# Will this change to a Trainium2 kernel pass its check?

The kernel runs 3 model parts in a row (ast, owsm, falcon3) on the 8 cores of one Trainium2 chip. It is written with Tile and Bass and kept as a source tree under src/, which a build step joins into one file. The check builds it, runs it in the instruction-level simulator with the race detector on, and compares the outputs with a reference. The source before the change passes.

## The change

~~~diff
--- a/src/ast/config.py
+++ b/src/ast/config.py
@@ -1,8 +1,8 @@
 LAYERS, D, KT, FF = 2, 768, 6, 3072
 Q, HALF = 320, 40
 Q_TILES = ((0, 107), (107, 107), (214, 106))
-LOADS = [("a0up5", "a1up0"), ("a1down4", "out0")]
-EXCHANGES = ["gather_a0", "scatter_a0", "gather_a1", "scatter_a1", "y0"]
+LOADS = [("a0up5", "a1oB"), ("a1down2", "out0")]
+EXCHANGES = ["gather_a0a", "gather_a0b", "scatter_a0", "gather_a1a", "gather_a1b", "scatter_a1", "y0"]
 TURN_BANKS, OUT_BANKS, BACK_BANKS, UP_BANKS, BIAS_BANK, WARM_BANK = (4, 5), (0, 1), (4, 5), (2, 3, 6, 7), 7, 6
-WARM_NORM, WARM_GATHER, WARM_SCATTER, WARM_FEED = 10, (7, 13), 6, 5
+WARM_NORM, WARM_GATHER, WARM_SCATTER, WARM_FEED = 10, (6, 11), 6, 5
 
--- a/src/ast/norm.py
+++ b/src/ast/norm.py
@@ -12,15 +12,16 @@
     root = norm.moments(s, 2, halves[-1][1])
     halves = norm.turn(s, TURN_BANKS, KT, norm.centre(s, x, D, root))
     s.free.take(s.dve, s.act, of=["xmine"])
-    marks = []
+    got = []
     for i, (ps, mark) in enumerate(halves):
-        out = a["xmine"][:, 240 * i:240 * i + 240].rearrange("p (k t) -> p k t", t=T)
+        c = slice(240 * i, 240 * i + 240)
         line, copy = ((s.dve, nc.vector.tensor_copy), (s.act, nc.scalar.copy))[i]
         line.wait(mark)
-        marks.append(line.step(copy(out, ps)))
-        s.free.give(TURN_BANKS[i], marks[i])
-    got, sent = s.exchange.gather(f"gather_a{l}", a["hall"][:], a["xmine"][:, 0:KT * T], "R p f -> S p R f", marks)
-    s.free.give("xmine", sent)
+        copied = line.step(copy(a["xmine"][:, c].rearrange("p (k t) -> p k t", t=T), ps))
+        s.free.give(TURN_BANKS[i], copied)
+        arrival, sent = s.exchange.gather(f"gather_a{l}" + "ab"[i], a["hall"][:, :, c], a["xmine"][:, c], "R p f -> S p R f", [copied])
+        s.free.give("xmine", sent)
+        got.append(arrival)
     return got
 def feed_forward(s, l, halves):
     nc, x = s.nc, s.a["x"][0:T, 0:D]
--- a/src/ast/project.py
+++ b/src/ast/project.py
@@ -21,39 +21,44 @@
     nc, a, pe, w = s.nc, s.a, s.pe, s.stream.get(f"a{l}qkv")
     hall = a["hall"][:].rearrange("p c (k t) -> p c k t", k=KT)
     warm.keep(s, WARM_BANK, WARM_GATHER[l])
-    pe.wait(folded, got)
     half = bass.ds((s.core(pe) % 2) * HALF, HALF)
-    def chain(bank, lo, rhs):
-        s.free.take(pe, of=[bank])
-        for k in range(KT):
-            mm = nc.tensor.matmul(a.bank(bank, Q), w[:, k, lo:lo + 128], rhs(k), start=k == 0, stop=k == KT - 1)
-        return pe.step(mm)
-    def keys(banks, lo):
-        return [chain(b, lo, lambda k: hall[:, 4 * i:4 * i + 4, k, :]) for i, b in enumerate(banks)][-1]
-    def queries(bank, lo):
-        return chain(bank, lo, lambda k: hall[:, :, k, half])
+    def keys(i):
+        return lambda k: hall[:, 4 * i:4 * i + 4, k, :]
+    products = [(b, lo, rhs) for lo, q, (k0, k1, qb) in ((192, 0, (0, 1, 2)), (320, 128, (4, 5, 3))) for b, lo, rhs in
+                ((k0, lo, keys(0)), (k1, lo, keys(1)), (qb, q, lambda k: hall[:, :, k, half]))]
+    s.free.take(pe, of=[b for b, _, _ in products])
+    pe.wait(folded)
+    done = {}
+    for h in range(2):
+        pe.wait(got[h])
+        for b, lo, rhs in products:
+            for k in range(3 * h, 3 * h + 3):
+                mm = nc.tensor.matmul(a.bank(b, Q), w[:, k, lo:lo + 128], rhs(k), start=k == 0, stop=k == KT - 1)
+            if h:
+                done[b] = pe.step(mm)
     marks = []
-    for block, c, lo, kb, qb in ((0, KA, 192, (0, 1), 2), (1, KB, 320, (4, 5), 3)):
+    for block, c, kb, qb in ((0, KA, (0, 1), 2), (1, KB, (4, 5), 3)):
         n = (128, 64)[block]
-        s.act.wait(keys(kb, lo), biases)
+        s.act.wait(done[kb[1]], biases)
         out = a["kt"][0:n, block, :].rearrange("p (i c) -> p i c", i=2)
         copied = s.act.step(nc.scalar.activation(out, a.bank(kb[0], Q, 2)[0:n], ACT.Identity, bias=bias(s, c, slice(0, n))))
         for b in kb:
             s.free.give(b, copied)
-        s.dve.wait(queries(qb, 128 * block), biases)
+        s.dve.wait(done[qb], biases)
         for h in range(2 - block):
             rows = slice(64 * h, 64 * h + 64)
             out = a["qt"][rows, block, Q * h:Q * h + Q]
-            done = s.dve.step(nc.vector.tensor_scalar(out, a.bank(qb, Q)[rows], bias(s, (QA, QB)[block], rows), 0.125, ALU.add, ALU.mult))
-        marks.append((copied, done))
-        s.free.give(qb, done)
+            mark = s.dve.step(nc.vector.tensor_scalar(out, a.bank(qb, Q)[rows], bias(s, (QA, QB)[block], rows), 0.125, ALU.add, ALU.mult))
+        marks.append((copied, mark))
+        s.free.give(qb, mark)
     return marks
 def relay(s, got):
     nc, a = s.nc, s.a
-    s.pool.wait(got)
-    for i in range(2):
-        src = a["hall"][:, 4 * i:4 * i + 4].rearrange("p c (k t) -> p k c t", k=KT)
-        mark = s.pool.step(nc.gpsimd.tensor_copy(a["hallk"][:].rearrange("p k (c t) -> p k c t", c=C)[:, :, 4 * i:4 * i + 4], src))
+    for h in range(2):
+        s.pool.wait(got[h])
+        for i in range(2):
+            src = a["hall"][:, 4 * i:4 * i + 4].rearrange("p c (k t) -> p k c t", k=KT)[:, 3 * h:3 * h + 3]
+            mark = s.pool.step(nc.gpsimd.tensor_copy(a["hallk"][:, 3 * h:3 * h + 3].rearrange("p k (c t) -> p k c t", c=C)[:, :, 4 * i:4 * i + 4], src))
     return mark
 class Values:
     def __init__(self, s, l, relayed):
--- a/src/owsm/config.py
+++ b/src/owsm/config.py
@@ -2,7 +2,7 @@
 TAPS, MERGE_TAPS = 5, 3
 WIN, EDGE = 82, 3
 LOADS = ("mup0", "up1")
-EXCHANGES = ["gather_o", "edges", "scatter_o"]
+EXCHANGES = ["gather_oa", "gather_ob", "edges", "scatter_o"]
 TURN_BANKS, UNIT_BANKS, GATE_BANKS, UNIT_TURN_BANKS, BIAS_BANK = (4, 5), (2, 3), (0, 1), (6, 7), 7
 CONV_BANKS, LOC_BANKS, ATT_BANKS, MERGE_BANKS = (0, 1), (2, 3), (4, 5), ((6, 7), (0, 1))
 FLIP_BANKS = (2, 3)
--- a/src/owsm/norm.py
+++ b/src/owsm/norm.py
@@ -19,14 +19,15 @@
     root = norm.moments(s, 4, halves[-1][1])
     halves = norm.turn(s, TURN_BANKS, XT, norm.centre(s, y, 128 * XT, root))
     s.free.take(s.dve, s.act, of=["xmine"])
-    copied = []
+    copied, got = [], []
     for i, (ps, mark) in enumerate(halves):
-        out = a["xmine"][:, 240 * i:240 * i + 240].rearrange("p (k t) -> p k t", t=T)
+        c = slice(240 * i, 240 * i + 240)
         line, copy = ((s.dve, nc.vector.tensor_copy), (s.act, nc.scalar.copy))[i]
         line.wait(mark)
-        copied.append(line.step(copy(out, ps)))
-    got, sent = s.exchange.gather("gather_o", a["hall"][:], a["xmine"][:, 0:XT * T], "R p f -> S p R f", copied)
-    s.free.give("xmine", sent)
+        copied.append(line.step(copy(a["xmine"][:, c].rearrange("p (k t) -> p k t", t=T), ps)))
+        arrival, sent = s.exchange.gather("gather_o" + "ab"[i], a["hall"][:, :, c], a["xmine"][:, c], "R p f -> S p R f", [copied[i]])
+        s.free.give("xmine", sent)
+        got.append(arrival)
     marks = [None, None]
     for half, line in ((0, s.dve), (1, s.act)):
         line.wait(halves[half][1], copied[0], copied[1])
--- a/src/owsm/project.py
+++ b/src/owsm/project.py
@@ -25,14 +25,17 @@
 def keys_and_queries(s, got, folded, biases, cleared):
     nc, a, pe, w = s.nc, s.a, s.pe, s.stream.get("oqkv")
     hall = a["hall"][:].rearrange("p c (k t) -> p c k t", k=XT)
-    pe.wait(folded, got)
+    products = [(b, n, i) for n, banks in ((K, (0, 1)), (Q, (2, 3))) for i, b in enumerate(banks)]
+    s.free.take(pe, of=[b for b, _, _ in products])
+    pe.wait(folded)
     done = {}
-    for n, banks in ((K, (0, 1)), (Q, (2, 3))):
-        for i, b in enumerate(banks):
-            s.free.take(pe, of=[b])
-            for k in range(XT):
+    for h in range(2):
+        pe.wait(got[h])
+        for b, n, i in products:
+            for k in range(3 * h, 3 * h + 3):
                 mm = nc.tensor.matmul(a.bank(b, 320), w[:, n, k, :], hall[:, 4 * i:4 * i + 4, k, :], start=k == 0, stop=k == XT - 1)
-        done[n] = pe.step(mm)
+            if h:
+                done[n] = pe.step(mm)
     s.act.wait(done[K], biases)
     out = a["kt"][:, 0, :].rearrange("p (i c) -> p i c", i=2)
     keys = s.act.step(nc.scalar.activation(out, a.bank(0, 320, 2), ACT.Identity, bias=a["biases"][:, K:K + 1]))
@@ -46,10 +49,11 @@
     return keys, queries
 def relay(s, got):
     nc, a = s.nc, s.a
-    s.pool.wait(got)
-    for i in range(2):
-        src = a["hall"][:, 4 * i:4 * i + 4].rearrange("p c (k t) -> p k c t", k=XT)
-        mark = s.pool.step(nc.gpsimd.tensor_copy(a["hallk"][:].rearrange("p k (c t) -> p k c t", c=C)[:, :, 4 * i:4 * i + 4], src))
+    for h in range(2):
+        s.pool.wait(got[h])
+        for i in range(2):
+            src = a["hall"][:, 4 * i:4 * i + 4].rearrange("p c (k t) -> p k c t", k=XT)[:, 3 * h:3 * h + 3]
+            mark = s.pool.step(nc.gpsimd.tensor_copy(a["hallk"][:, 3 * h:3 * h + 3].rearrange("p k (c t) -> p k c t", c=C)[:, :, 4 * i:4 * i + 4], src))
     return mark
 class Values:
     def __init__(self, s, relayed):
~~~

## Review

The change splits the gathers of hall into two halves and adds exchange names. Where are the exchange, the free list and the names EXCHANGES and LOADS defined and used?

~~~text
$ grep -rnE 'EXCHANGES|LOADS|class |def gather|def scatter|xmine|hallk?"' src
src/schedule.py:22:class Result:
src/schedule.py:64:    names = ast_config.EXCHANGES + owsm_config.EXCHANGES + falcon_config.EXCHANGES
src/schedule.py:65:    shared = [a[n][:] for n in ("hall", "recv", "edges", "fall", "fgot", "fout")] + [y0.rows[:, :], y1.rows[:, :]]
src/common/tokens.py:4:class Product:
src/common/arena.py:19:    ("xhat", [P, 1024], BF), ("xmine", [P, 8 * T], BF), ("hmine", [P, 8, T], BF), ("yt", [P, 8, T], BF), ("hall", [P, C, 6 * T], BF), ("send", [P, 672], BF),
src/common/arena.py:23:    ("hallk", [P, 6, C * T], BF), ("qt", [P, 2, 640], BF), ("kt", [P, 2, 640], BF), ("v", [P, 5, 192], BF), ("prob", [P, 3, 640], BF), ("probt", [P, 2, 5, P], BF),
src/common/arena.py:34:    plan([("fall", [P, C, 8 * T], BF), ("fh", [P, 16, 96], BF), ("fsilu", [P, 2, 384], F32), ("fhid", [P, 8, 96], BF)], ATTEND["hallk"][0]),
src/common/arena.py:42:class Arena:
src/common/stream.py:4:class Piece:
src/common/stream.py:11:class Stream:
src/common/order.py:1:class Line:
src/common/order.py:15:class Loads:
src/common/order.py:23:class Arrival:
src/common/order.py:29:class Credits:
src/common/state.py:3:class State:
src/common/vectors.py:3:class Rows:
src/common/vectors.py:23:class Columns:
src/common/attention.py:4:class Tile:
src/common/attention.py:7:class Pipeline:
src/common/exchange.py:3:class Exchange:
src/common/exchange.py:13:    def gather(self, name, out, in_, pattern, after):
src/common/exchange.py:15:    def scatter(self, name, out, in_, pattern, after):
src/owsm/norm.py:21:    s.free.take(s.dve, s.act, of=["xmine"])
src/owsm/norm.py:24:        out = a["xmine"][:, 240 * i:240 * i + 240].rearrange("p (k t) -> p k t", t=T)
src/owsm/norm.py:28:    got, sent = s.exchange.gather("gather_o", a["hall"][:], a["xmine"][:, 0:XT * T], "R p f -> S p R f", copied)
src/owsm/norm.py:29:    s.free.give("xmine", sent)
src/owsm/config.py:4:LOADS = ("mup0", "up1")
src/owsm/config.py:5:EXCHANGES = ["gather_o", "edges", "scatter_o"]
src/owsm/edges.py:12:def gather(s, ready, cleared):
src/owsm/layer.py:2:from src.owsm.config import LOADS
src/owsm/layer.py:10:    s.stream.allow(LOADS[0], unit_marks[0])
src/owsm/layer.py:20:    s.stream.allow(LOADS[1], s.exchange.left("scatter_o"))
src/owsm/project.py:27:    hall = a["hall"][:].rearrange("p c (k t) -> p c k t", k=XT)
src/owsm/project.py:51:        src = a["hall"][:, 4 * i:4 * i + 4].rearrange("p c (k t) -> p k c t", k=XT)
src/owsm/project.py:52:        mark = s.pool.step(nc.gpsimd.tensor_copy(a["hallk"][:].rearrange("p k (c t) -> p k c t", c=C)[:, :, 4 * i:4 * i + 4], src))
src/owsm/project.py:54:class Values:
src/owsm/project.py:66:                mm = nc.tensor.matmul(out, a["hallk"][:, k, t:t + 128], w[:, V, k, :], start=False, stop=k == XT - 1)
src/ast/norm.py:14:    s.free.take(s.dve, s.act, of=["xmine"])
src/ast/norm.py:17:        out = a["xmine"][:, 240 * i:240 * i + 240].rearrange("p (k t) -> p k t", t=T)
src/ast/norm.py:22:    got, sent = s.exchange.gather(f"gather_a{l}", a["hall"][:], a["xmine"][:, 0:KT * T], "R p f -> S p R f", marks)
(58 lines in all)
~~~

The grep put the Exchange class in src/common/exchange.py, with gather at line 13, and Line, Arrival and Credits in src/common/order.py. How does an exchange allot semaphores and arrival counts for a name?

~~~text
$ cat -n src/common/exchange.py | sed -n '1,60p'
1	from src.common.order import Arrival
2	CORES = [list(range(8))]
3	class Exchange:
4	    def __init__(self, s, handle, names):
5	        self.s, self.cc = s, handle
6	        self.got = {n: Arrival(handle.sems[2 * i]) for i, n in enumerate(names)}
7	        self.sent = {n: Arrival(handle.sems[2 * i + 1]) for i, n in enumerate(names)}
8	    def _send(self, name, out, in_, after, how):
9	        nc, got, sent = self.s.nc, self.got[name], self.sent[name]
10	        self.s.pool.wait(*after)
11	        inc = self.cc.remote_dma_broadcast_einops(out, in_, remote_sem=got.handle, local_sem=sent.handle, **how)
12	        return got.add(inc), sent.add(nc.gpsimd.remote_dma_broadcast_local_sem_inc)
13	    def gather(self, name, out, in_, pattern, after):
14	        return self._send(name, out, in_, after, {"repeat": pattern})
15	    def scatter(self, name, out, in_, pattern, after):
16	        return self._send(name, out, in_, after, {"rearrange": pattern})
17	    def left(self, name):
18	        return self.sent[name], self.sent[name].n
19	    def settle(self):
20	        self.s.pool.wait(*[(e, e.n) for e in (*self.sent.values(), *self.got.values()) if e.n])
~~~

The grep put Line, Loads, Arrival and Credits in src/common/order.py at lines 1, 15, 23 and 29. How do wait, take and give keep their marks, and does give replace or add?

~~~text
$ cat -n src/common/order.py | sed -n '1,70p'
1	class Line:
2	    def __init__(self, tc, eng, name):
3	        self.eng, self.sem, self.n, self.seen = eng, tc.alloc_semaphore(name), 0, {}
4	    def step(self, inst):
5	        inst.then_inc(self.sem, 1)
6	        self.n += 1
7	        return self, self.n
8	    def last(self):
9	        return self, self.n
10	    def wait(self, *marks):
11	        for by, n in marks:
12	            if n > self.seen.get(by, 0):
13	                self.eng.wait_ge(by.sem, n)
14	                self.seen[by] = n
15	class Loads:
16	    def __init__(self, tc, name):
17	        self.sem, self.n = tc.alloc_semaphore(name), 0
18	    def start(self, dma):
19	        dma.then_inc(self.sem, 16)
20	        self.n += 16
21	    def all(self):
22	        return self, self.n
23	class Arrival:
24	    def __init__(self, handle):
25	        self.handle, self.sem, self.n = handle, handle.sem, 0
26	    def add(self, n):
27	        self.n += n
28	        return self, self.n
29	class Credits:
30	    def __init__(self):
31	        self.users = {}
32	    def take(self, *lines, of):
33	        for name in of:
34	            marks = self.users.pop(name, ())
35	            for line in lines:
36	                line.wait(*marks)
37	    def give(self, name, *marks):
38	        self.users[name] = [*self.users.get(name, ()), *marks]
~~~

The grep showed schedule.py line 64 joining the EXCHANGES lists of three configs and line 65 listing shared tensors. How do the names become semaphores, and in which order do the phases run?

~~~text
$ cat -n src/schedule.py | sed -n '1,80p'
1	from src.ast import config as ast_config
2	from src.ast import layer as ast_layer
3	from src.ast import norm as ast_norm
4	from src.ast import plan as ast_plan
5	from src.common import setup
6	from src.common.arena import BF, T
7	from src.common.exchange import CORES, Exchange
8	from src.common.section import section
9	from src.common.state import State
10	from src.common.stream import Stream
11	from src.falcon3 import config as falcon_config
12	from src.falcon3 import down, hidden
13	from src.falcon3 import norm as falcon_norm
14	from src.falcon3 import plan as falcon_plan
15	from src.owsm import config as owsm_config
16	from src.owsm import edges
17	from src.owsm import layer as owsm_layer
18	from src.owsm import norm as owsm_norm
19	from src.owsm import plan as owsm_plan
20	from src.owsm import positions
21	from src.owsm import taps
22	class Result:
23	    def __init__(self, s, name, width):
24	        self.s, self.name, self.width = s, name, width
25	        self.rows, self.home = s.nc.dram_tensor(name, [640, width], BF, addr_space="Shared"), s.tc.alloc_semaphore(name + "_home")
26	    def send(self, after):
27	        self.got, gone = self.s.exchange.gather(self.name, self.rows[:, :], self.s.a["y_bf"][0:T, 0:self.width], "R t d -> S (R t) d", after)
28	        self.s.free.give("y_bf", gone)
29	    def arrive(self):
30	        self.s.pool.wait(self.got)
31	        self.s.nc.gpsimd.drain().then_inc(self.home, 1)
32	    def done(self):
33	        return self.home, 1, [self.rows[:, :]]
34	    def store(self, out):
35	        s = self.s
36	        s.nc.sync.dma_start(out=out[:, :], in_=self.rows[:, :], max_dma_last_dim=2048, cond=s.core(s.sp) == 0)
37	def ast(s):
38	    x, loaded = s.a["y_bf"], setup.begin(s)
39	    halves = [(loaded, ast_norm.stats(s, x)(b, loaded)) for b in range(2)]
40	    clean, made, hankel = [], [], []
41	    def columns():
42	        for i, c in enumerate(s.cols[1:]):
43	            c.turn(s.ident, ast_config.TURN_BANKS[i])
44	        clean.append(edges.clear(s))
45	    def first():
46	        setup.rest(s)
47	        hankel.append(positions.load(s))
48	    def diagonals(l):
49	        made.append(taps.build(s, l, ast_config.LAYERS))
50	    def bias():
51	        s.toeplitz = positions.flip(s, hankel[0])
52	    def nothing():
53	        pass
54	    for l in range(ast_config.LAYERS):
55	        others = [bias if l else first, nothing if l else columns, lambda: diagonals(l)]
56	        each = owsm_norm.stats(s) if l == ast_config.LAYERS - 1 else ast_norm.stats(s, s.a["x"])
57	        halves = ast_layer.run(s, l, x, halves, others, each)
58	        x = s.a["x"]
59	    return halves, made[-1], clean[0]
60	def run(tc, ins, outs):
61	    s = State(tc, ins, outs)
62	    nc, a = s.nc, s.a
63	    y0, y1 = Result(s, "y0", 768), Result(s, "y1", 1024)
64	    names = ast_config.EXCHANGES + owsm_config.EXCHANGES + falcon_config.EXCHANGES
65	    shared = [a[n][:] for n in ("hall", "recv", "edges", "fall", "fgot", "fout")] + [y0.rows[:, :], y1.rows[:, :]]
66	    with nc.allow_low_precision("bf16 matmul operands"), tc.collective(replica_groups=CORES, shared_outs=shared, sems=2 * len(names)) as handle:
67	        s.exchange = Exchange(s, handle, names)
68	        pieces = ast_plan.pieces(ins) + owsm_plan.pieces(ins) + falcon_plan.pieces(ins)
69	        s.stream = Stream(tc, s.sp, s.pe, a.touch, pieces)
70	        with section(s, "ast"):
71	            mark, made, clean = ast(s)
72	        with section(s, "owsm", [y0.done()]):
73	            marks = owsm_layer.attention(s, mark, clean, y0)
74	        y0.store(outs[0])
75	        with section(s, "branches"):
76	            mark = owsm_layer.branches(s, *marks, made)
77	        with section(s, "hidden", [y1.done()]):
78	            got = falcon_norm.send(s, mark)
79	            y1.send([got])
80	            hid = hidden.run(s, falcon_norm.gain(s, got))
~~~

These lines showed that each exchange name owns two semaphores, that pool waits before each send, that give appends marks, and that sems is twice the length of names. Who consumes got in an ast layer, and what stands around it?

~~~text
$ cat -n src/ast/layer.py | sed -n '1,60p'
1	from src.ast import attend, feed, norm, output, project
2	from src.ast.config import LOADS
3	def run(s, l, x, halves, others, each):
4	    got = norm.attention(s, l, x, halves)
5	    others[0]()
6	    folded, biases = project.prepare(s, l)
7	    s.stream.allow(LOADS[l][0], s.pe.last())
8	    ready = project.keys_and_queries(s, l, got, folded, biases)
9	    arrived = attend.run(s, l, ready, project.relay(s, got))
10	    s.stream.allow(LOADS[l][1], s.exchange.left(f"scatter_a{l}"))
11	    others[1]()
12	    out = output.run(s, l, arrived)
13	    return feed.run(s, l, out, others[2], each)
~~~

The schedule lines showed ast layers running first, then owsm, and a Stream built from the pieces of three plans. How does Stream place pieces, what does allow do with the LOADS names, and which waits guard a load?

~~~text
$ cat -n src/common/stream.py | sed -n '1,60p'
1	from src.common import arena
2	from src.common.order import Loads
3	LANES, SHORT = 3, 2048
4	class Piece:
5	    def __init__(self, name, shape, parts, late=False):
6	        self.name, self.shape, self.parts, self.late = name, shape, parts, late
7	        self.bytes = arena.size(shape, arena.BF)
8	def by_rows(name, src):
9	    k = src.shape[0] // 128
10	    return Piece(name, [128, k, src.shape[1]], [((slice(None), j), src[128 * j:128 * j + 128, :]) for j in range(k)])
11	class Stream:
12	    def __init__(self, tc, sp, pe, touch, pieces):
13	        self.nc, self.sp, self.pe, self.touch, self.pieces = tc.nc, sp, pe, touch, pieces
14	        self.lanes = [Loads(tc, f"lane{i}") for i in range(LANES)]
15	        self.index = {p.name: i for i, p in enumerate(pieces)}
16	        self.next, self.limit, self.gates, self.marks, self.used, self.tile, self.landed = 0, 0, {}, {}, [], {}, {}
17	        at, live = arena.RING, []
18	        for i, p in enumerate(pieces):
19	            if at + p.bytes > arena.END:
20	                at = arena.RING
21	            p.at, at = at, at + p.bytes
22	            p.need = max((j + 1 for j, q in live if q.at < p.at + p.bytes and p.at < q.at + q.bytes), default=0)
23	            live = [(j, q) for j, q in live if j >= p.need] + [(i, p)]
24	    def allow(self, last, *marks):
25	        self.gates[self.limit] = marks
26	        self.limit = self.index[last] + 1
27	        self.run()
28	    def run(self):
29	        while self.next < self.limit and self.pieces[self.next].need <= len(self.used):
30	            p, lane = self.pieces[self.next], self.lanes[self.next % LANES]
31	            self.sp.wait(lane.all(), *self.gates.pop(self.next, ()), *self.used[p.need - 1:p.need] if p.need else ())
32	            t = self.tile[p.name] = self.touch(self.nc.alloc_sbuf_tensor_at("w_" + p.name, p.shape, arena.BF, offset=p.at))
33	            for where, src in p.parts:
34	                lane.start(self.nc.sync.dma_start(out=t[where], in_=src, max_dma_last_dim=SHORT))
35	            self.landed[p.name] = lane.all()
36	            self.next += 1
37	    def get(self, name, *lines):
38	        for line in lines or (self.pe,):
39	            line.wait(self.landed[name])
40	        return self.touch(self.tile[name])
41	    def done(self, name, mark):
42	        last = self.index[name]
43	        for i in range(len(self.used), last + 1):
44	            if i == last or not self.pieces[i].late:
45	                self.marks.setdefault(i, mark)
46	        while len(self.used) in self.marks:
47	            self.used.append(max([self.marks[len(self.used)], *self.used[-1:]], key=lambda m: m[1]))
48	        self.run()
~~~

The diff changes two LOADS entries of ast, a1up0 and a1down4, to a1oB and a1down2, and the schedule lines showed pieces coming from the ast plan. Do those piece names exist?

~~~text
$ cat -n src/ast/plan.py | sed -n '1,60p'
1	from src.ast.config import D, FF, KT, LAYERS
2	from src.common.stream import Piece, by_rows
3	ALL = slice(None)
4	def pieces(ins):
5	    out = []
6	    for l in range(LAYERS):
7	        parts = [((ALL, ALL, slice(192 * i, 192 * i + 192)), ins["ast_w_" + n][l].rearrange("(k p) n -> p k n", p=128)) for i, n in enumerate("qkv")]
8	        out.append(Piece(f"a{l}qkv", [128, KT, 576], parts))
9	        wo = ins["ast_w_o"][l].rearrange("(g r) n -> r g n", g=4)
10	        out.append(Piece(f"a{l}oA", [128, 4, D], [((ALL, g), wo[0:128, g]) for g in range(4)]))
11	        out.append(Piece(f"a{l}oB", [128, 4, D], [((slice(64, 128), g), wo[128:192, g]) for g in range(4)]))
12	        out += [Piece(f"a{l}up{k}", [128, FF], [(ALL, ins["ast_w_up"][l, 128 * k:128 * k + 128, :])]) for k in range(KT)]
13	        out += [by_rows(f"a{l}down{i}", ins["ast_w_down"][l, 512 * i:512 * i + 512, :]) for i in range(6)]
14	    return out
15	def names(n):
16	    return [f"a{l}b_{n}" for l in range(LAYERS)]
17	def rows(ins):
18	    up = ins["ast_b_up"][:, :].rearrange("l (r f) -> (l r) f", f=1024)
19	    return [(0, names("up"), FF // 1024, up, 0), (6, names("o"), 1, ins["ast_b_o"][:, :], 0), (8, names("down"), 1, ins["ast_b_down"][:, :], 0)]
20	def projection_rows(ins):
21	    return [(0, names(n), 1, ins["ast_b_" + n][:, :], 192 * i) for i, n in enumerate("qkv")]
22	def columns(ins):
23	    return [([f"a{l}{n}" for l in range(LAYERS)], ins["ast_" + n][:, :].rearrange("l (k f) -> (l k) f", f=128)) for n in ("g_a", "b_a", "g_m", "b_m")]
24	BIAS16 = ("a0b_a", LAYERS * KT)
~~~

The diff rewrites products and relay in src/ast/project.py, whose earlier and later lines nothing has printed. What uses the banks, got and hallk before and after the changed lines?

~~~text
$ cat -n src/ast/project.py | sed -n '1,80p'
1	import concourse.bass as bass
2	from concourse import mybir
3	from src.ast.config import BIAS_BANK, HALF, KT, Q, WARM_BANK, WARM_GATHER
4	from src.common import fold, warm
5	from src.common.arena import C, T
6	ALU, ACT = mybir.AluOpType, mybir.ActivationFunctionType
7	QA, QB, KA, KB = range(4)
8	COLUMNS = {QA: ("q", 0), QB: ("q", 128), KA: ("k", 0), KB: ("k", 128)}
9	PART = {"q": 0, "k": 192, "v": 384}
10	def prepare(s, l):
11	    w = s.stream.get(f"a{l}qkv", s.pe, s.dve)
12	    norm_bias = [s.cols[0].col16(f"a{l}b_a", k) for k in range(KT)]
13	    columns = [(f"a{l}b_{n}", lo, [w[:, k, PART[n] + lo:PART[n] + lo + 128] for k in range(KT)], norm_bias) for n, lo in COLUMNS.values()]
14	    _, biases = fold.bias_columns(s, BIAS_BANK, 0, columns, [s.qrows.ready(), s.cols[0].ready])
15	    used, row = fold.value_row(s, BIAS_BANK, f"a{l}b_v", [w[:, k, 384:576] for k in range(KT)], norm_bias)
16	    s.pe.wait(row)
17	    return fold.gains(s, w, w, [s.cols[0].col(f"a{l}g_a", k) for k in range(KT)], [used]), biases
18	def bias(s, c, rows=slice(0, 128)):
19	    return s.a["biases"][rows, c:c + 1]
20	def keys_and_queries(s, l, got, folded, biases):
21	    nc, a, pe, w = s.nc, s.a, s.pe, s.stream.get(f"a{l}qkv")
22	    hall = a["hall"][:].rearrange("p c (k t) -> p c k t", k=KT)
23	    warm.keep(s, WARM_BANK, WARM_GATHER[l])
24	    pe.wait(folded, got)
25	    half = bass.ds((s.core(pe) % 2) * HALF, HALF)
26	    def chain(bank, lo, rhs):
27	        s.free.take(pe, of=[bank])
28	        for k in range(KT):
29	            mm = nc.tensor.matmul(a.bank(bank, Q), w[:, k, lo:lo + 128], rhs(k), start=k == 0, stop=k == KT - 1)
30	        return pe.step(mm)
31	    def keys(banks, lo):
32	        return [chain(b, lo, lambda k: hall[:, 4 * i:4 * i + 4, k, :]) for i, b in enumerate(banks)][-1]
33	    def queries(bank, lo):
34	        return chain(bank, lo, lambda k: hall[:, :, k, half])
35	    marks = []
36	    for block, c, lo, kb, qb in ((0, KA, 192, (0, 1), 2), (1, KB, 320, (4, 5), 3)):
37	        n = (128, 64)[block]
38	        s.act.wait(keys(kb, lo), biases)
39	        out = a["kt"][0:n, block, :].rearrange("p (i c) -> p i c", i=2)
40	        copied = s.act.step(nc.scalar.activation(out, a.bank(kb[0], Q, 2)[0:n], ACT.Identity, bias=bias(s, c, slice(0, n))))
41	        for b in kb:
42	            s.free.give(b, copied)
43	        s.dve.wait(queries(qb, 128 * block), biases)
44	        for h in range(2 - block):
45	            rows = slice(64 * h, 64 * h + 64)
46	            out = a["qt"][rows, block, Q * h:Q * h + Q]
47	            done = s.dve.step(nc.vector.tensor_scalar(out, a.bank(qb, Q)[rows], bias(s, (QA, QB)[block], rows), 0.125, ALU.add, ALU.mult))
48	        marks.append((copied, done))
49	        s.free.give(qb, done)
50	    return marks
51	def relay(s, got):
52	    nc, a = s.nc, s.a
53	    s.pool.wait(got)
54	    for i in range(2):
55	        src = a["hall"][:, 4 * i:4 * i + 4].rearrange("p c (k t) -> p k c t", k=KT)
56	        mark = s.pool.step(nc.gpsimd.tensor_copy(a["hallk"][:].rearrange("p k (c t) -> p k c t", c=C)[:, :, 4 * i:4 * i + 4], src))
57	    return mark
58	class Values:
59	    def __init__(self, s, l, relayed):
60	        self.s, self.l, self.relayed, self.marks = s, l, relayed, []
61	    def part(self, i):
62	        s, nc, a, pe = self.s, self.s.nc, self.s.a, self.s.pe
63	        b, n, w = (6, 7, 6)[i], (2, 2, 1)[i], s.stream.get(f"a{self.l}qkv")
64	        pe.wait(self.relayed)
65	        s.free.take(pe, of=[b])
66	        for j in range(n):
67	            t, out = 128 * (2 * i + j), a.bank(b, 384)[:, 192 * j:192 * j + 192]
68	            nc.tensor.matmul(out, a["ident"][:, 0:1].broadcast_to([128, 128]), a["vrow"][:], start=True, stop=False)
69	            for k in range(KT):
70	                mm = nc.tensor.matmul(out, a["hallk"][:, k, t:t + 128], w[:, k, 384:576], start=False, stop=k == KT - 1)
71	        used = pe.step(mm)
72	        line, copy = ((s.act, nc.scalar.copy), (s.dve, nc.vector.tensor_copy), (s.act, nc.scalar.copy))[i]
73	        line.wait(used)
74	        self.marks.append(line.step(copy(a["v"][:, 2 * i:2 * i + n, :].rearrange("p j c -> p (j c)"), a.bank(b, 192 * n))))
75	        s.free.give(b, self.marks[-1])
76	        if i == 2:
77	            s.stream.done(f"a{self.l}qkv", used)
78	    def ready(self):
79	        self.s.pe.wait(*self.marks)
~~~

The ast lines showed pe waiting on got before the chains, hallk filled by pool, and free marks appended per bank; ring offsets depend on pieces alone. The grep at the start showed the owsm keys at src/owsm/project.py line 27 and its relay near line 51. Which banks, marks and weight pieces do the owsm products use around the change?

~~~text
$ cat -n src/owsm/project.py | sed -n '1,80p'
1	from concourse import mybir
2	from src.common import fold
3	from src.common.arena import C, T
4	from src.owsm.config import BIAS_BANK, KT, XT
5	ALU, ACT = mybir.AluOpType, mybir.ActivationFunctionType
6	Q, K, V = range(3)
7	def prepare(s):
8	    nc, v, w = s.nc, s.dve, s.stream.get("oqkv", s.pe, s.dve)
9	    norm_bias = [s.cols[1].col16("b_a", k) for k in range(KT)]
10	    _, biases = fold.bias_columns(s, BIAS_BANK, 0, [(f"b_{n}", 0, [w[:, i, k, :] for k in range(KT)], norm_bias) for i, n in enumerate("qk")], [])
11	    used, row = fold.value_row(s, BIAS_BANK, "b_v", [w[:, V, k, :] for k in range(KT)], norm_bias)
12	    s.pe.wait(row)
13	    by_tile = w[:].rearrange("p n k f -> p k n f")
14	    v.wait(fold.gains(s, by_tile, by_tile, [s.cols[1].col("g_a", k) for k in range(KT)], [used]))
15	    return v.step(nc.vector.tensor_tensor(by_tile[:, 0:KT - XT], by_tile[:, 0:KT - XT], by_tile[:, XT:KT], ALU.add)), biases
16	def clear(s):
17	    g = s.pool
18	    s.free.take(g, of=["send"])
19	    g.step(s.nc.gpsimd.memset(s.a["mixn"][:], 0.0))
20	    for h in range(2):
21	        g.wait(g.last())
22	        g.step(s.nc.gpsimd.memset(s.a["qt"][64 - 64 * h:128 - 64 * h, h, :], 0.0))
23	    g.wait(g.last())
24	    return g.last()
25	def keys_and_queries(s, got, folded, biases, cleared):
26	    nc, a, pe, w = s.nc, s.a, s.pe, s.stream.get("oqkv")
27	    hall = a["hall"][:].rearrange("p c (k t) -> p c k t", k=XT)
28	    pe.wait(folded, got)
29	    done = {}
30	    for n, banks in ((K, (0, 1)), (Q, (2, 3))):
31	        for i, b in enumerate(banks):
32	            s.free.take(pe, of=[b])
33	            for k in range(XT):
34	                mm = nc.tensor.matmul(a.bank(b, 320), w[:, n, k, :], hall[:, 4 * i:4 * i + 4, k, :], start=k == 0, stop=k == XT - 1)
35	        done[n] = pe.step(mm)
36	    s.act.wait(done[K], biases)
37	    out = a["kt"][:, 0, :].rearrange("p (i c) -> p i c", i=2)
38	    keys = s.act.step(nc.scalar.activation(out, a.bank(0, 320, 2), ACT.Identity, bias=a["biases"][:, K:K + 1]))
39	    s.dve.wait(done[Q], biases, cleared)
40	    for h in range(2):
41	        r = slice(64 * h, 64 * h + 64)
42	        out = a["qt"][r, h, :].rearrange("p (i c) -> p i c", i=2)
43	        queries = s.dve.step(nc.vector.tensor_scalar(out, a.bank(2, 320, 2)[r], a["biases"][r, Q:Q + 1], 0.125, ALU.add, ALU.mult))
44	    for b in range(4):
45	        s.free.give(b, keys if b < 2 else queries)
46	    return keys, queries
47	def relay(s, got):
48	    nc, a = s.nc, s.a
49	    s.pool.wait(got)
50	    for i in range(2):
51	        src = a["hall"][:, 4 * i:4 * i + 4].rearrange("p c (k t) -> p k c t", k=XT)
52	        mark = s.pool.step(nc.gpsimd.tensor_copy(a["hallk"][:].rearrange("p k (c t) -> p k c t", c=C)[:, :, 4 * i:4 * i + 4], src))
53	    return mark
54	class Values:
55	    def __init__(self, s, relayed):
56	        self.s, self.relayed, self.marks = s, relayed, []
57	    def part(self, i):
58	        s, nc, a, pe = self.s, self.s.nc, self.s.a, self.s.pe
59	        (b, j0, n), w = ((6, 0, 4), (7, 4, 1))[i], s.stream.get("oqkv")
60	        pe.wait(self.relayed)
61	        s.free.take(pe, of=[b])
62	        for j in range(n):
63	            t, out = 128 * (j0 + j), a.bank(b, 512)[:, 128 * j:128 * j + 128]
64	            nc.tensor.matmul(out, a["ident"][:, 0:1].broadcast_to([128, 128]), a["vrow"][:, 0:128], start=True, stop=False)
65	            for k in range(XT):
66	                mm = nc.tensor.matmul(out, a["hallk"][:, k, t:t + 128], w[:, V, k, :], start=False, stop=k == XT - 1)
67	        used = pe.step(mm)
68	        s.act.wait(used)
69	        self.marks.append(s.act.step(nc.scalar.copy(a["v"][:, j0:j0 + n, 0:128], a.bank(b, 128 * n).rearrange("p (j f) -> p j f", j=n))))
70	        s.free.give(b, self.marks[-1])
71	        if i == 1:
72	            s.stream.done("oqkv", used)
73	    def ready(self):
74	        self.s.pe.wait(*self.marks)
~~~

Two semaphores per name go to tc.collective, so three more names ask for six more. The falcon list has not been printed. How many names does EXCHANGES hold in all, which semaphores does src/ allocate elsewhere, and where is xmine given or taken besides the two norm files?

~~~text
$ grep -rnE 'EXCHANGES =|alloc_semaphore|Line\(|Loads\(|"xmine"|exchange\.(gather|scatter|left)' src
src/schedule.py:25:        self.rows, self.home = s.nc.dram_tensor(name, [640, width], BF, addr_space="Shared"), s.tc.alloc_semaphore(name + "_home")
src/schedule.py:27:        self.got, gone = self.s.exchange.gather(self.name, self.rows[:, :], self.s.a["y_bf"][0:T, 0:self.width], "R t d -> S (R t) d", after)
src/common/section.py:4:    end, done, s.a.touched = s.tc.alloc_semaphore("end_" + name), {}, {}
src/common/arena.py:19:    ("xhat", [P, 1024], BF), ("xmine", [P, 8 * T], BF), ("hmine", [P, 8, T], BF), ("yt", [P, 8, T], BF), ("hall", [P, C, 6 * T], BF), ("send", [P, 672], BF),
src/common/stream.py:14:        self.lanes = [Loads(tc, f"lane{i}") for i in range(LANES)]
src/common/order.py:3:        self.eng, self.sem, self.n, self.seen = eng, tc.alloc_semaphore(name), 0, {}
src/common/order.py:17:        self.sem, self.n = tc.alloc_semaphore(name), 0
src/common/setup.py:10:    x = Loads(s.tc, "x")
src/common/state.py:9:        self.pe, self.act, self.dve, self.pool, self.sp = (Line(tc, e, n) for n, e in engines.items())
src/common/vectors.py:5:        self.s, self.name, self.where, self.loads = s, tile, {}, Loads(s.tc, tile)
src/common/vectors.py:25:        self.s, self.where, self.block, self.loads, self.at16 = s, {}, block, Loads(s.tc, f"cols{block}"), at16
src/owsm/norm.py:21:    s.free.take(s.dve, s.act, of=["xmine"])
src/owsm/norm.py:24:        out = a["xmine"][:, 240 * i:240 * i + 240].rearrange("p (k t) -> p k t", t=T)
src/owsm/norm.py:28:    got, sent = s.exchange.gather("gather_o", a["hall"][:], a["xmine"][:, 0:XT * T], "R p f -> S p R f", copied)
src/owsm/norm.py:29:    s.free.give("xmine", sent)
src/owsm/config.py:5:EXCHANGES = ["gather_o", "edges", "scatter_o"]
src/owsm/edges.py:19:    return s.exchange.gather("edges", a["edges"][:, 1:9], a["edge"][:], "R p s e -> S p R s e", [mark])[0]
src/owsm/layer.py:20:    s.stream.allow(LOADS[1], s.exchange.left("scatter_o"))
src/owsm/attend.py:26:    return s.exchange.scatter("scatter_o", recv, windows, "R p s t -> s p R t", [s.dve.last()])[0]
src/owsm/positions.py:7:    loads = Loads(s.tc, "positions")
src/ast/norm.py:14:    s.free.take(s.dve, s.act, of=["xmine"])
src/ast/norm.py:17:        out = a["xmine"][:, 240 * i:240 * i + 240].rearrange("p (k t) -> p k t", t=T)
src/ast/norm.py:22:    got, sent = s.exchange.gather(f"gather_a{l}", a["hall"][:], a["xmine"][:, 0:KT * T], "R p f -> S p R f", marks)
src/ast/norm.py:23:    s.free.give("xmine", sent)
src/ast/config.py:5:EXCHANGES = ["gather_a0", "scatter_a0", "gather_a1", "scatter_a1", "y0"]
src/ast/layer.py:10:    s.stream.allow(LOADS[l][1], s.exchange.left(f"scatter_a{l}"))
src/ast/attend.py:28:    arrived, free = s.exchange.scatter(f"scatter_a{l}", got(a), sent(a), "R p s b t -> s p b (R t)", [done[-1]])
src/falcon3/down.py:24:    return s.exchange.scatter("scatter_f", a["fgot"][0:N], a["fpart"][0:N], "R t (S c) -> S t R c", sent)[0]
src/falcon3/down.py:26:    loads = Loads(s.tc, "fres")
src/falcon3/down.py:41:    return s.exchange.gather("result", a["fout"][0:N], a["ffin"][0:N], "R t c -> S t R c", [done])[0]
src/falcon3/norm.py:17:    s.free.take(s.dve, of=["xmine"])
src/falcon3/norm.py:20:    copied = s.dve.step(nc.vector.tensor_copy(a["xmine"][:].rearrange("p (t k) -> p t k", k=XT), ps.rearrange("p k t -> p t k")))
src/falcon3/norm.py:22:    got, sent = s.exchange.gather("gather_f", a["fall"][:], a["xmine"][:], "R p f -> S p R f", [copied])
src/falcon3/norm.py:23:    s.free.give("xmine", sent)
src/falcon3/config.py:2:EXCHANGES = ["gather_f", "y1", "scatter_f", "result"]
~~~

The names add up to fifteen: seven of ast, four of owsm and four of falcon, hence thirty semaphores for the collective. The scatter that lets a core start the next gather is at line 28 of src/ast/attend.py by the grep. Does that scatter follow this core's reads of hall and hallk?

~~~text
$ cat -n src/ast/attend.py | sed -n '1,60p'
1	from concourse import mybir
2	from src.ast import project
3	from src.ast.config import Q, Q_TILES
4	from src.common.attention import MIX, Pipeline, Tile
5	ALU = mybir.AluOpType
6	def sent(a):
7	    return a["send"][:, 0:640].rearrange("p (s b t) -> p s b t", s=8, b=2)
8	def got(a):
9	    return a["recv"][:, 0:640].rearrange("p (b c) -> p b c", b=2)
10	def run(s, l, ready, relayed):
11	    nc, a = s.nc, s.a
12	    tiles = []
13	    for h in range(3):
14	        b, off, v0 = (0, Q * h, 0) if h < 2 else (1, 0, 64)
15	        for lo, n in Q_TILES:
16	            tiles.append(Tile(a["qt"][:, b, off + lo:off + lo + n], a["kt"][:, b, :], lambda j, v0=v0: a["v"][:, j, v0:v0 + 128], n, h, (MIX[0], lo), (MIX[1], lo), ready[b]))
17	    s.free.take(s.dve, of=["send"])
18	    done = []
19	    def part(h):
20	        return slice(0, 64) if h == 0 else slice(64, 128), Q
21	    def finish(h, mixed, root):
22	        out, mixed, root = sent(a)[part(h)[0], :, h // 2, :], mixed.rearrange("p (c t) -> p c t", c=8), root.rearrange("p (c t) -> p c t", c=8)
23	        done.append(s.dve.step(nc.vector.tensor_tensor(out, mixed, root, ALU.mult)))
24	        return done[-1]
25	    values = project.Values(s, l, relayed)
26	    values.part(0)
27	    Pipeline(s, tiles, lambda t: t % 2 == 1, part, finish).run({1: lambda: values.part(1), 2: lambda: values.part(2), 3: values.ready})
28	    arrived, free = s.exchange.scatter(f"scatter_a{l}", got(a), sent(a), "R p s b t -> s p b (R t)", [done[-1]])
29	    s.free.give("send", free)
30	    return arrived
~~~

The lines showed the scatter after this core's hall reads. The diff shows part of src/ast/norm.py, not its stats or the feed_forward body. Which marks precede the copies into xmine, and what feeds halves?

~~~text
$ cat -n src/ast/norm.py | sed -n '1,45p'
1	from concourse import mybir
2	from src.ast.config import D, KT, TURN_BANKS, WARM_BANK, WARM_NORM
3	from src.common import norm, warm
4	from src.common.arena import T
5	ALU, ACT = mybir.AluOpType, mybir.ActivationFunctionType
6	def stats(s, x):
7	    return lambda b, mark: norm.stat(s, b, x[0:T, 384 * b:384 * b + 384], mark)
8	def attention(s, l, x, halves):
9	    nc, a = s.nc, s.a
10	    if l:
11	        warm.keep(s, WARM_BANK, WARM_NORM)
12	    root = norm.moments(s, 2, halves[-1][1])
13	    halves = norm.turn(s, TURN_BANKS, KT, norm.centre(s, x, D, root))
14	    s.free.take(s.dve, s.act, of=["xmine"])
15	    marks = []
16	    for i, (ps, mark) in enumerate(halves):
17	        out = a["xmine"][:, 240 * i:240 * i + 240].rearrange("p (k t) -> p k t", t=T)
18	        line, copy = ((s.dve, nc.vector.tensor_copy), (s.act, nc.scalar.copy))[i]
19	        line.wait(mark)
20	        marks.append(line.step(copy(out, ps)))
21	        s.free.give(TURN_BANKS[i], marks[i])
22	    got, sent = s.exchange.gather(f"gather_a{l}", a["hall"][:], a["xmine"][:, 0:KT * T], "R p f -> S p R f", marks)
23	    s.free.give("xmine", sent)
24	    return got
25	def feed_forward(s, l, halves):
26	    nc, x = s.nc, s.a["x"][0:T, 0:D]
27	    root = norm.moments(s, 2, halves[-1][1])
28	    s.table("gelu_apprx_tanh")
29	    halves = norm.turn(s, TURN_BANKS, KT, norm.centre(s, x, D, root))
30	    s.free.take(s.dve, of=["hmine"])
31	    marks = []
32	    for i, (ps, mark) in enumerate(halves):
33	        s.dve.wait(mark)
34	        for k in range(3):
35	            g, b = (s.cols[0].col(f"a{l}{n}_m", 3 * i + k) for n in "gb")
36	            marks.append(s.dve.step(nc.vector.tensor_scalar(s.a["hmine"][:, 3 * i + k, :], ps[:, k, :], g, b, ALU.mult, ALU.add)))
37	        s.free.give(TURN_BANKS[i], marks[-1])
38	    return marks
~~~

Half b may land while pe reads half a, in interleaved columns of hall; how strided footprints are compared was not shown, nor were ring limits. Banks stay ordered: act waits for done of banks 0, 1, 4 and 5 before reading them, dve for banks 2 and 3. Does the check confirm that the split gathers pass?

## Verdict

1. The change splits each hall gather into columns 0-239 and 240-479; products and relay take k 0-2 after got[0], k 3-5 after got[1].
2. Reads: formerly one got guarded hall. Now columns 80k to 80k+79 keep k 0-2 inside half a, so each read follows its arrival.
3. Counts: exchange.py lines 6-7 give each name its own two semaphores; 7+4+4 names need 30.
4. Reuse of xmine: order.py line 38 appends both sent marks; the takes in the ast and owsm norms make dve and act wait for both, the take in falcon3/norm.py (line 17) makes dve wait.
5. Overwriting hall from another core: attend.py line 28 scatters after done[-1]; Values waits on relayed (project.py line 64) and pe ran the keys earlier. The next gather follows norm.turn, likely behind that arrival, since output.run takes arrived (layer.py line 12).
6. Banks: six separate accumulations in ast, four in owsm; each is taken first, and act or dve waits on done.
7. Order: waits name marks built earlier, in program order, so no cycle appears in the lines read.
8. Stream: a1oB and a1down2 exist (plan.py lines 11, 13); need and placement come from pieces alone, so loads only start later.
9. Open: whether the detector widens strided writes, and library limits on sends. The first weighs most; nothing read shows widening, so it likely passes.

Forecast: passes.

## The check

~~~text
tile_stack_ast_owsm_falcon3.py: 44 modules, 1502 lines
Relative error of output 0 in the simulator: 4.431e-03
Relative error of output 1 in the simulator: 5.516e-03
Relative error of output 2 in the simulator: 6.318e-03
1 passed
~~~

## What the pass rests on

The check passed, so the split sends ran without a reported race. The safety then rests on the separate wait for half b ahead of k 3-5. What are the exact lines in the changed src/owsm/project.py, and does another wait of pe stand between the halves?

~~~text
$ cat -n src/owsm/project.py | sed -n '24,60p'
24	    return g.last()
25	def keys_and_queries(s, got, folded, biases, cleared):
26	    nc, a, pe, w = s.nc, s.a, s.pe, s.stream.get("oqkv")
27	    hall = a["hall"][:].rearrange("p c (k t) -> p c k t", k=XT)
28	    products = [(b, n, i) for n, banks in ((K, (0, 1)), (Q, (2, 3))) for i, b in enumerate(banks)]
29	    s.free.take(pe, of=[b for b, _, _ in products])
30	    pe.wait(folded)
31	    done = {}
32	    for h in range(2):
33	        pe.wait(got[h])
34	        for b, n, i in products:
35	            for k in range(3 * h, 3 * h + 3):
36	                mm = nc.tensor.matmul(a.bank(b, 320), w[:, n, k, :], hall[:, 4 * i:4 * i + 4, k, :], start=k == 0, stop=k == XT - 1)
37	            if h:
38	                done[n] = pe.step(mm)
39	    s.act.wait(done[K], biases)
40	    out = a["kt"][:, 0, :].rearrange("p (i c) -> p i c", i=2)
41	    keys = s.act.step(nc.scalar.activation(out, a.bank(0, 320, 2), ACT.Identity, bias=a["biases"][:, K:K + 1]))
42	    s.dve.wait(done[Q], biases, cleared)
43	    for h in range(2):
44	        r = slice(64 * h, 64 * h + 64)
45	        out = a["qt"][r, h, :].rearrange("p (i c) -> p i c", i=2)
46	        queries = s.dve.step(nc.vector.tensor_scalar(out, a.bank(2, 320, 2)[r], a["biases"][r, Q:Q + 1], 0.125, ALU.add, ALU.mult))
47	    for b in range(4):
48	        s.free.give(b, keys if b < 2 else queries)
49	    return keys, queries
50	def relay(s, got):
51	    nc, a = s.nc, s.a
52	    for h in range(2):
53	        s.pool.wait(got[h])
54	        for i in range(2):
55	            src = a["hall"][:, 4 * i:4 * i + 4].rearrange("p c (k t) -> p k c t", k=XT)[:, 3 * h:3 * h + 3]
56	            mark = s.pool.step(nc.gpsimd.tensor_copy(a["hallk"][:, 3 * h:3 * h + 3].rearrange("p k (c t) -> p k c t", c=C)[:, :, 4 * i:4 * i + 4], src))
57	    return mark
58	class Values:
59	    def __init__(self, s, relayed):
60	        self.s, self.relayed, self.marks = s, relayed, []
~~~

The lines showed pe.wait(got[h]) at line 33 as the wait on an arrival in keys_and_queries, with no other wait between the two halves; line 53 gives pool its own waits. Does pe reading k 3-5 behind got[0] alone make the detector report a race on hall?

In keys_and_queries of src/owsm/project.py, line 33 makes pe wait for got[1], the arrival of gather_ob, before the products read k 3-5 of hall. Each half has its own semaphore, so the arrival of gather_oa orders nothing about columns 240-479. With pe waiting on got[0] in both passes, the remote writes of gather_ob and these matmul reads have no order between them. The pool waits in relay stay and do not hold pe here. The race detector should report a data race on hall, even if the bytes happen to arrive in time.

~~~diff
--- a/src/owsm/project.py
+++ b/src/owsm/project.py
@@ -30,7 +30,7 @@
     pe.wait(folded)
     done = {}
     for h in range(2):
-        pe.wait(got[h])
+        pe.wait(got[0])
         for b, n, i in products:
             for k in range(3 * h, 3 * h + 3):
                 mm = nc.tensor.matmul(a.bank(b, 320), w[:, n, k, :], hall[:, 4 * i:4 * i + 4, k, :], start=k == 0, stop=k == XT - 1)
~~~

The build should succeed and the run should stop with a RaceCondition on hall, between a Tensor Engine matmul at src/owsm/project.py line 36 and the remote write of gather_ob sent in src/owsm/norm.py.

~~~text
tile_stack_ast_owsm_falcon3.py: 44 modules, 1502 lines
E   concourse.bass_interp.WorkerRaceCondition: Worker process crashed during simulation: 4 (exit code 1)
E   Worker 4 raised bass_rust.RaceCondition: Multi-core race on timed_kernel/hall_111: prior op issued by core 1, current op issued by core 3 (detected on core 3)
E   READ(timed_kernel/hall_111) without proper synchronization with prior op WRITE(timed_kernel/hall_111) that updates collective_16_88 to 14, but this READ only waited on collective_16_88 >= 0.
E   Prior Instruction I-2372 :  PL RemoteDMABroadcastHostgenTriggerAnt wait:S[act]>=68 out=[dt.bfloat16@timed_kernel/hall_111_set+240:[[3840, 128], [480, 8], [1, 240]]] in=[dt.bfloat16@timed_kernel/xmine_108_set+240:[[640, 128], [1, 240]]] contiguous_bytes=480 remote_sem=124 remote_sem_name=collective_16_88 local_sem_update=SyncUpdate(sync_type='semaphore', id=125, ant_name='collective_17_88', update_mode='sem-add-imm', update_value=16, update_reg=None) src_stride_d=0 src_stride_i=262144 src_stride_j=0 dst_stride_s=960 dst_stride_i=262144 dst_stride_j=0 dim_i=128 dim_j=1 dst_shared=False cce=0 cce_dtype=0 replica_group_size=8 port_peer_only=False  layer=timed_kernel
E   Current Instruction I-2625 :  PE Matmult out=[dt.float32@banks_set:[[4096, 128], [1, 320]]] in=[dt.bfloat16@timed_kernel/hall_111_set+240:[[3840, 128], [480, 4], [1, 80]], dt.bfloat16@timed_kernel/w_oqkv_1772_set+1408:[[3072, 128], [1, 128]]] start_tensor_calc=False stop_tensor_calc=False tile_size=(128, 128) tile_position=(0, 0)  layer=timed_kernel
E   Prior WRITE AP: PhysicalAccessPattern(ap=[[3840, 128], [1, 240]], offset=720, dtype=dt.bfloat16, dynamic_ap_info=None, memref='timed_kernel/hall_111', memsetref='timed_kernel/hall_111_set', shape_register=None, bass_ap=None)
E   Current READ AP: PhysicalAccessPattern(ap=[[3840, 128], [480, 4], [1, 80]], offset=240, dtype=dt.bfloat16, dynamic_ap_info=None, memref='timed_kernel/hall_111', memsetref='timed_kernel/hall_111_set', shape_register=None, bass_ap=None)
E   Shadow view of prior WRITE:118
E   Shadow view of current READ:214
E   Prior Instruction Traceback:
E     File "test_sim_stack_ast_owsm_falcon3.py", line 1161, in test_tile_stack_ast_owsm_falcon3
E       _rtest()
E     File "test_sim_stack_ast_owsm_falcon3.py", line 867, in test_tile_stack_ast_owsm_falcon3
E       _ret = tile_stack_ast_owsm_falcon3_kernel(tc, ins, outs)
E     File "src/main.py:9, in tile_stack_ast_owsm_falcon3_kernel
E       schedule__run(tc, ins, outs)
E     File "src/schedule.py:73, in schedule__run
E       marks = owsm_layer__attention(s, mark, clean, y0)
E     File "src/owsm/layer.py:5, in owsm_layer__attention
E       got, hloc = owsm_norm__run(s, halves)
E     File "src/owsm/norm.py:28, in owsm_norm__run
E       arrival, sent = s.exchange.gather("gather_o" + "ab"[i], a["hall"][:, :, c], a["xmine"][:, c], "R p f -> S p R f", [copied[i]])
E     File "src/common/exchange.py:14, in gather
E       return self._send(name, out, in_, after, {"repeat": pattern})
E     File "src/common/exchange.py:11, in _send
E       inc = self.cc.remote_dma_broadcast_einops(out, in_, remote_sem=got.handle, local_sem=sent.handle, **how)
E     File "concourse/tile.py", line 989, in remote_dma_broadcast_einops
E     File "concourse/bass.py", line 830, in remote_dma_broadcast_einops
E   Current Instruction Traceback:
E     File "test_sim_stack_ast_owsm_falcon3.py", line 1161, in test_tile_stack_ast_owsm_falcon3
E       _rtest()
E     File "test_sim_stack_ast_owsm_falcon3.py", line 867, in test_tile_stack_ast_owsm_falcon3
E       _ret = tile_stack_ast_owsm_falcon3_kernel(tc, ins, outs)
E     File "src/main.py:9, in tile_stack_ast_owsm_falcon3_kernel
E       schedule__run(tc, ins, outs)
E     File "src/schedule.py:73, in schedule__run
E       marks = owsm_layer__attention(s, mark, clean, y0)
E     File "src/owsm/layer.py:12, in owsm_layer__attention
E       ready = owsm_project__keys_and_queries(s, got, folded, biases, cleared)
E     File "src/owsm/project.py:36, in owsm_project__keys_and_queries
E       mm = nc.tensor.matmul(a.bank(b, 320), w[:, n, k, :], hall[:, 4 * i:4 * i + 4, k, :], start=k == 0, stop=k == owsm_config__XT - 1)
E   caused by RuntimeError: in instruction I-2625: OpDebugInfo(OpDebugInfoData { op_name: None, tensorizer_id: None, filename: Some("tile_stack_ast_owsm_falcon3.py"), lineno: Some(1044), bass_funcname: Some("owsm_project__keys_and_queries"), kernel_name: Some("test_tile_stack_ast_owsm_falcon3:timed_kernel"), 
1 failed
~~~

## Why

In the changed src/owsm/project.py, line 33 makes pe wait on got[h] before its matmuls read three k-slices of hall. In src/common/exchange.py gather_oa and gather_ob each have an arrival semaphore; gather_ob brings columns 240-479. The change passed. With got[0] in both passes, the run stopped with a RaceCondition: the matmul at line 36 on core 3 read hall from column 240, against core 1's write of gather_ob, having waited on collective_16_88 no further than 0. The runs do not isolate the same wait in src/ast/project.py, the pool waits in relay, the banks or the reuse of xmine.

In these runs, matmul reads of hall held where pe had waited for the arrival that brought their columns, and raced where it had waited for the other half's arrival in its place.

Read before the verdict: src/common/exchange.py:1-60, src/common/order.py:1-70, src/schedule.py:1-80, src/ast/layer.py:1-60, src/common/stream.py:1-60, src/ast/plan.py:1-60, src/ast/project.py:1-80, src/owsm/project.py:1-80, src/ast/attend.py:1-60, src/ast/norm.py:1-45.
